# Will this change to a Trainium2 kernel pass its check?

The kernel runs 3 model parts in a row (olmo, olmoed, whisper) on the 8 cores of one Trainium2 chip. It is written with Tile and Bass and kept as a source tree under src/, which a build step joins into one file. The check builds it, runs it in the instruction-level simulator with the race detector on, and compares the outputs with a reference. The source before the change passes.

## The change

~~~diff
--- a/src/common/handover.py
+++ b/src/common/handover.py
@@ -1,14 +1,17 @@
 from src.common.isa import ALU, CORES
 def rows_to_all(k, rows, x):
     k.ex.swap(x[:], rows, "x", repeat="R (t b) c -> S (R t) (b c)", sizes={"b": 8})
-def sums_to_all(k, y, halves):
-    k.ex.swap(halves[:], y[:], "y", repeat="R p f -> S p R f")
-def add_halves(k, halves, x):
+def sums_to_all(k, y, halves, rows):
+    k.ex.swap(halves[0:rows], y[0:rows], "y", repeat="R p f -> S p R f")
+def sums_to_rank0(k, y, halves, rows):
+    k.nc.gpsimd.tensor_copy(halves[rows:, 0], y[rows:])
+    k.ex.to_rank0(halves[rows:], "y_rest")
+def add_halves(k, halves, x, ms, rows):
     die, w = CORES // 2, halves.shape[2]
-    add = lambda m: k.nc.vector.tensor_tensor(out=x[:, w * m : w * (m + 1)], in0=halves[:, m], in1=halves[:, die + m], op=ALU.add)
-    return [add(m) for m in range(die)][0]
-def store_slots(k, out, slots):
-    store(k, out.rearrange("(r t) (b c) -> (t b) r c", r=CORES, b=8), slots)
+    add = lambda m: k.nc.vector.tensor_tensor(out=x[rows, w * m : w * (m + 1)], in0=halves[rows, m], in1=halves[rows, die + m], op=ALU.add)
+    return [add(m) for m in ms]
+def store_slots(k, out, slots, queue=None):
+    store(k, out.rearrange("(r t) (b c) -> (t b) r c", r=CORES, b=8), slots, queue)
 def store(k, out, rows, queue=None):
     (queue or k.nc.scalar).dma_start(out=out, in_=rows)
 
--- a/src/common/products.py
+++ b/src/common/products.py
@@ -10,7 +10,8 @@
     for n, copy in enumerate(copies(k, letters)):
         ps, cols = bank(n), slice(width * n, width * (n + 1))
         product(ps[:], cols)
-        copy(out[:, cols], ps[:])
+        last = copy(out[:, cols], ps[:])
+    return last
 def transposes(k, ps, blocks, ident=None):
     for j, block in enumerate(blocks):
         k.nc.tensor.transpose(ps[:, j], block, k.c.ident[:] if ident is None else ident)
--- a/src/olmo/plan.py
+++ b/src/olmo/plan.py
@@ -25,8 +25,8 @@
         "y_own1": ([P, YW], F32),
         "ssq_all0": ([2 * CORES, P], F32),
         "ssq_all1": ([2 * CORES, P], F32),
+        "mix_all1": ([P, CORES, H, P],),
         "mix_all0": ([P, CORES, H, P],),
-        "mix_all1": ([P, CORES, H, P],),
     },
     sets=("ssq0", "ssq1", "mix0", "mix1"),
     reuse={
--- a/src/olmo/stages.py
+++ b/src/olmo/stages.py
@@ -127,8 +127,8 @@
     norm_and_add(k, 0, 2, k.tile("rows0", [P, CW])[:])
     rows_to_all(k, k.rows0[:], next_x)
     sent = k.ex.let_go(k.rows0[0:1, 0:1])
-    gate_up(k, 1, range(2, 6))
-    for t in range(6, 14):
+    gate_up(k, 1, range(2, 9))
+    for t in range(9, 14):
         k.fill.add(gate_up, k, 1, (t,))
     k.fill.add(second_hidden, k)
     down_units(k, 1, (6, 7), copies(k, "ADAD"))
--- a/src/olmoed/loads.py
+++ b/src/olmoed/loads.py
@@ -52,7 +52,7 @@
 def attention_loads(k):
     return [x for n in ("w_q", "w_k", "w_v") for x in head_loads(k, n)] + out_loads(k)
 def expert_loads(k):
-    return gate_up_loads(k, 0, ("w_gate",), (2, 3)) + gate_up_loads(k, 0, ("w_up",))
+    return gate_up_loads(k, 0, ("w_gate",), (2, 3)) + gate_up_loads(k, 1, ("w_up",), (0, 1, 2))
 def late_expert_loads(k):
-    return gate_up_loads(k, 0, ("w_gate",), (0, 1)) + gate_up_loads(k, 1, ("w_gate", "w_up"))
+    return gate_up_loads(k, 0, ("w_gate",), (0, 1)) + gate_up_loads(k, 1, ("w_up",), (3,)) + gate_up_loads(k, 1, ("w_gate",))
 
--- a/src/olmoed/outproj.py
+++ b/src/olmoed/outproj.py
@@ -4,8 +4,9 @@
 def send_partial_rows(k):
     part = k.tile("part", [T, D], area="out", at=0)
     product = lambda ps, cols: contract(k, ps, lambda h: k.mixT[:, h], lambda h: k.w_o[h][:, cols], range(HL))
-    column_blocks(k, part, 512, "DADA", lambda n: k.turn([T, 512]), product)
+    last = column_blocks(k, part, 512, "DADA", lambda n: k.turn([T, 512]), product)
     k.ex.swap(k.parts, part[:], "parts", rearrange="R (S a) f -> S (R a) f")
+    return last
 def send_residual_rows(k):
     rows = k.tile("x2_rows", [TR * STEP, D], area="out", at=0)
     terms = [(t[:].rearrange("p a i -> p (a i)"), src) for t, src in ((k.own, k.x), (k.rowsel, k.parts))]
--- a/src/olmoed/plan.py
+++ b/src/olmoed/plan.py
@@ -24,12 +24,12 @@
     "cols": Span("rest", 38.75, 1),
 }
 TURN = (0, 1, 2, 3)
-TURN_LATER = (2, 3, 4, 0, 1)
+TURN_LATER = (4, 0, 1, 2, 3)
 BANK = {"warm": 5, "sums0": 6, "sums1": 7}
 def receive(k, before):
     k.st_every = before.ssq_all[0]
     k.parts, k.x2, k.x2_tile = flat(before.y_all1), flat(before.mix_all0), before.mix_all0
     k.hid_all = k.parts.rearrange("p (r f) -> p r f", r=TEAM)
 OVERFLOW = Phase("over_c", {"over_every": ([128, CORES, F],)}, sets=("over",))
-SUMS = Phase("hidden", {"halves": ([T, CORES, DT],)}, sets=("y",))
+SUMS = Phase("hidden", {"halves": ([T, CORES, DT],)}, sets=("y", "y_rest"))
 
--- a/src/olmoed/stages.py
+++ b/src/olmoed/stages.py
@@ -6,7 +6,7 @@
 from src.olmoed.config import DC, F, T
 from src.olmoed.constants import own_tokens, spread_expert_gain, spread_gates, spread_input_gain
 from src.olmoed.experts import exchange_hidden, gate_up_half, gather_tokens, hidden, token_rms
-from src.olmoed.loads import down_loads, expert_loads
+from src.olmoed.loads import down_loads, expert_loads, gate_up_loads, late_expert_loads
 from src.olmoed.plan import TURN_LATER
 from src.olmoed.outproj import send_partial_rows, send_residual_rows
 from src.olmoed.qkv import input_rms, project, transpose_x
@@ -32,22 +32,23 @@
     value_rows(k)
     k.fill.emit(2)
     raw_scores(k)
-    k.fill.emit(7)
-    k.banks.take_turns(TURN_LATER)
-    loads = expert_loads(k)
-    k.stream(loads)
+    k.stream(expert_loads(k))
+    k.fill.emit(3)
     norm_factors(k)
-    k.fill.emit(3)
     attend(k)
 def partial_rows(k):
-    send_partial_rows(k)
-    k.fill.emit(3)
+    sent = send_partial_rows(k)
+    k.fill.emit(1)
+    k.banks.take_turns(TURN_LATER)
+    k.stream(gate_up_loads(k, 0, ("w_up",)), behind=sent)
+    k.fill.emit(4)
     spread_gates(k)
     spread_expert_gain(k)
     assign_slots(k)
     slots_on_partitions(k)
     count_tokens(k)
     k.fill.drain()
+    k.stream(late_expert_loads(k))
 def finished_rows(k):
     send_residual_rows(k)
 def experts(k):
--- a/src/schedule.py
+++ b/src/schedule.py
@@ -1,4 +1,4 @@
-from src.common.handover import add_halves, store, store_slots, sums_to_all
+from src.common.handover import add_halves, store, store_slots, sums_to_all, sums_to_rank0
 from src.common.isa import P
 from src.olmo import plan as olmo_plan
 from src.olmo import stages as olmo_stages
@@ -12,14 +12,12 @@
 from src.whisper import loads as whisper_loads
 from src.whisper import plan as whisper_plan
 from src.whisper import stages as whisper_stages
-from src.whisper.masks import masks_on_pool
-from src.whisper.vectors import vector_tiles
+from src.whisper.config import T as TEXT
 def run(olmo, olmoed, whisper):
-    for k in (olmoed, whisper):
-        k.tile("x", [P, D], area="x")
+    olmoed.tile("x", [P, D], area="x")
     run_olmo(olmo, olmoed)
     run_olmoed(olmo, olmoed, whisper)
-    run_whisper(whisper)
+    run_whisper(olmo, olmoed, whisper)
 def run_olmo(olmo, olmoed):
     with olmo.ex.phase(olmo_plan.PHASE, [*olmo_plan.PHASE.tiles(olmo), olmoed.x]):
         olmo_stages.start(olmo)
@@ -41,26 +39,31 @@
         olmoed_stages.partial_rows(olmoed)
         olmoed.stream(olmoed_loads.late_expert_loads(olmoed))
         olmoed_stages.finished_rows(olmoed)
-        store(olmo, olmo.out[0:P, :], olmoed.x[:])
         olmo_stages.last_rows(olmo)
         olmoed_stages.experts(olmoed)
 def run_olmoed(olmo, olmoed, whisper):
-    store_slots(olmo, olmo.out[P:, :], olmo.out_all)
     overflow(olmoed)
-    with olmoed.ex.phase(olmoed_plan.SUMS, olmoed_plan.SUMS.tiles(olmoed)):
-        masks_on_pool(whisper)
-        vector_tiles(whisper)
+    shared = olmoed_plan.SUMS.tiles(olmoed)
+    olmoed.nc.gpsimd.memset(olmoed.halves[TEXT:, 1:], 0.0)
+    with olmoed.ex.phase(olmoed_plan.SUMS, shared):
+        whisper_stages.prepare(whisper)
         whisper.stream(whisper_loads.first_loads(whisper))
         down(olmoed)
-        sums_to_all(olmoed, olmoed.y, olmoed.halves)
-    arrived = add_halves(olmoed, olmoed.halves, whisper.x)
-    whisper.stream(whisper_loads.input_loads(whisper), behind=arrived)
-    store(olmoed, olmoed.out[:, :], whisper.x[:])
-def run_whisper(whisper):
+        sums_to_all(olmoed, olmoed.y, olmoed.halves, TEXT)
+        whisper_stages.start(whisper)
+        whisper.tile("x", [P, D], area="x")
+        *_, first = add_halves(olmoed, olmoed.halves, whisper.x, range(3), slice(0, TEXT))
+        whisper.stream(whisper_loads.input_loads(whisper), behind=first)
+        sums_to_rank0(olmoed, olmoed.y, olmoed.halves, TEXT)
+    add_halves(olmoed, olmoed.halves, whisper.x, (3,), slice(0, TEXT))
+    add_halves(olmoed, olmoed.halves, whisper.x, range(4), slice(TEXT, P))
+def run_whisper(olmo, olmoed, whisper):
     with whisper.ex.phase(whisper_plan.PHASE, whisper_stages.receive_buffers(whisper)):
-        whisper_stages.start(whisper)
         whisper_stages.self_attention_half(whisper)
         whisper_stages.cross_attention_half(whisper)
+        store(olmo, olmo.out[0:P, :], olmoed.x[:], whisper.nc.sync)
+        store_slots(olmo, olmo.out[P:, :], olmo.out_all, whisper.nc.sync)
+        store(olmoed, olmoed.out[:, :], whisper.x[:], whisper.nc.sync)
         whisper_stages.last_half(whisper)
     store(whisper, whisper.out[:, :], whisper.recf[:].rearrange("t r c -> t (r c)"), whisper.nc.sync)
 
--- a/src/whisper/layernorm.py
+++ b/src/whisper/layernorm.py
@@ -2,9 +2,7 @@
 from src.common.norms import inv_rms
 from src.common.products import keep_warm, transposes
 from src.whisper.config import COLS, D, EPS, KT, PAD, T
-from src.whisper.masks import build_perm
 from src.whisper.plan import PLAN
-from src.whisper.vectors import gain_bias_evac, gain_bias_rows
 EVAC = (("D", (0, 1, 2)), ("A", (3, 4)), ("D", (5, 6, 7)), ("A", (8, 9)))
 READY = (0, 3, 1, 4, 2, 5, 8, 6, 9, 7)
 def rstd_of(k, mv, tag):
@@ -39,11 +37,9 @@
         v.bn_stats(st[:, i, :], x[:, 320 * i:320 * (i + 1)])
     v.bn_aggr(mv[:], st[:])
     rstd = rstd_of(k, mv, "a")
-    build_perm(k)
     h = k.tile("h_a", [T, D], area="act")
     v.tensor_scalar(h[:], x, mv[:, 0:1], rstd[:], ALU.subtract, ALU.mult)
-    [gb] = gain_bias_evac(k, "a", gain_bias_rows(k, "a", "k0"))
-    return transpose_h(k, h, gb, k.perm[:], "a")
+    return transpose_h(k, h, k.gb_a, k.perm[:], "a")
 def residual_payload(k, ps, tag):
     pay = k.tile("pay_" + tag, [T, 86], F32, "act_m")
     pb = pay[:].bitcast(BF)[:, 0:COLS]
--- a/src/whisper/plan.py
+++ b/src/whisper/plan.py
@@ -6,8 +6,8 @@
     "early": Span("mid", 0, 64),
     "later": Span("low"),
     "act": Span("turn", 12),
-    "act_m": Span("turn", 0, 12),
-    "x": Span("rest", 0, 4),
+    "act_m": Span("turn", 0, 8),
+    "x": Span("turn", 8, 4),
     "const": Span("rest", 4, 4),
     "act_c": Span("rest", 8, 14),
     "recv": Span("rest", 22),
@@ -29,7 +29,7 @@
     sets=("mix", "x1", "maxima", "outputs", "mixA", "mixB", "x2", "down0", "down1", "rows"),
 )
 PLAN = {
-    "warm0": 6, "warm_a": 3, "qkvw": 4, "e3w": 14, "e4w": 17, "e5w": 2, "ln_m": 4,
+    "warm0": 26, "warm_a": 3, "qkvw": 4, "e3w": 14, "e4w": 17, "e5w": 2, "ln_m": 4,
     "e1": 14, "e2": 18, "ln_c": 3, "cq": 2, "per_pair": 2,
     "rescale_at": 5,
     "piece": 1280,
--- a/src/whisper/stages.py
+++ b/src/whisper/stages.py
@@ -6,31 +6,36 @@
 from src.whisper.cross_kv import CrossKV
 from src.whisper.layernorm import ln_gathered, ln_input
 from src.whisper.loads import down_loads, query_loads, value_loads
-from src.whisper.masks import copy_x_own, fills_on_pool, finish_masks
+from src.whisper.masks import build_perm, copy_x_own, fills_on_pool, finish_masks, masks_on_pool
 from src.whisper.mlp import mlp
 from src.whisper.plan import PHASE, PLAN
 from src.whisper.self_attn import project_qkv, self_attention, self_output
+from src.whisper.vectors import gain_bias_evac, gain_bias_rows, vector_tiles
 def receive_buffers(k):
     shared = PHASE.tiles(k)
     for t, n in ((k.recs_f, 3), (k.recmA, 1), (k.recmB, 2)):
         k.nc.gpsimd.memset(t[:, 8 * n * HALF:], 0.0)
     k.recs = k.recs_f[:, 0:24 * HALF].rearrange("p (r c) -> p r c", r=8)
     k.recd = (k.recd0[:], k.recd1[:])
-    k.nc.vector.memset(k.recf[:], 0.0)
+    k.nc.gpsimd.memset(k.recf[:, 1:], 0.0)
     return shared
+def prepare(k):
+    k.maps("gates")
+    masks_on_pool(k)
+    vector_tiles(k)
+    k.side = Side(k, "const")
+    build_perm(k)
+    finish_masks(k)
 def start(k):
     k.fill = Fill()
-    k.maps("gates")
-    k.nc.scalar.preload_act_table_set("natural_log_exp_and_others")
-    k.side = Side(k, "const")
+    keep_warm(k, PLAN["warm0"], "S1")
+    k.gb_a = gain_bias_evac(k, "a", gain_bias_rows(k, "a", "k0"))[0]
+def self_attention_half(k):
+    hT = ln_input(k)
     copy_x_own(k)
     fills_on_pool(k)
-    keep_warm(k, PLAN["warm0"], "S1")
     k.kv = CrossKV(k)
-def self_attention_half(k):
-    hT = ln_input(k)
     keep_warm(k, PLAN["warm_a"], "S1")
-    finish_masks(k)
     qkv = project_qkv(k, hT)
     keep_warm(k, PLAN["qkvw"], "S1", 256)
     self_attention(k, *qkv)
~~~

## Review

The change moves expert loads, splits the last exchange of sums, and moves the whisper tile x to another span. Where does the change put x beside act_m and the receive buffers?

~~~text
$ cat -n src/whisper/plan.py | sed -n '1,40p'
1	from src.common.arena import Span
2	from src.common.exchange import Phase
3	from src.common.isa import F32
4	from src.whisper.config import COLS, GH, HALF, PAD, T
5	AREAS = {
6	    "early": Span("mid", 0, 64),
7	    "later": Span("low"),
8	    "act": Span("turn", 12),
9	    "act_m": Span("turn", 0, 12),
10	    "x": Span("rest", 0, 4),
11	    "const": Span("rest", 4, 4),
12	    "act_c": Span("rest", 8, 14),
13	    "recv": Span("rest", 22),
14	}
15	EARLY = ("w_k", "w_v", "w_q", "w_ck", "w_cq", "w_o")
16	BANK = {"k0": 0, "k1": 1, "k2": 2, "t0": 3, "S0": 4, "S0a": 4, "S0b": 5, "S1": 6, "S1a": 6, "S1b": 7}
17	PHASE = Phase(
18	    "recv",
19	    {
20	        **{name: ([128, n * (8 * HALF + PAD)],) for name, n in (("recs_f", 3), ("recmA", 1), ("recmB", 2))},
21	        "rec1": ([T, 8, 86], F32),
22	        "mrec": ([T, GH], F32),
23	        "orec": ([128, GH, HALF],),
24	        "rec2": ([T, 8, 86], F32),
25	        "recd0": ([T, 8, COLS // 2],),
26	        "recd1": ([T, 8, COLS // 2],),
27	        "recf": ([T, 8, COLS],),
28	    },
29	    sets=("mix", "x1", "maxima", "outputs", "mixA", "mixB", "x2", "down0", "down1", "rows"),
30	)
31	PLAN = {
32	    "warm0": 6, "warm_a": 3, "qkvw": 4, "e3w": 14, "e4w": 17, "e5w": 2, "ln_m": 4,
33	    "e1": 14, "e2": 18, "ln_c": 3, "cq": 2, "per_pair": 2,
34	    "rescale_at": 5,
35	    "piece": 1280,
36	    "kv_order": "T00 T01 T10 T11 T20 T21 K00 T30 K01 T31 K02 K03 T40 K04 T41 K05 K06 T50 K07 T51 K08 K09 "
37	                "K10 K11 K12 K13 K14 K15 K16 K17 K18 K19 H0 H2 H4 H6 H8 "
38	                "V00 V01 V10 V11 V20 V21 V30 V31 V40 V41 V50 V51",
39	    "v_evac": "AAADDD",
40	}
~~~

The whisper x now spans KiB 136 to 140 and act_m shrinks to 128 to 136; const sits at 172 to 176, act_c at 176 to 190, recv from 190. Hazards: (a) late stores of olmoed.x and olmo.out_all, (b) whisper x against an olmoed tile. Where does olmoed place its tiles?

~~~text
$ cat -n src/olmoed/plan.py | sed -n '1,34p'
1	from src.common.arena import Span
2	from src.common.exchange import Phase
3	from src.common.isa import CORES
4	from src.olmo.plan import flat
5	from src.olmoed.config import DT, F, T, TEAM
6	AREAS = {
7	    "gu0": Span("low"),
8	    "attn": Span("high"),
9	    "gu1": Span("mid", 0, 64, over=("attn",)),
10	    "const": Span("const", 5.75, 2.25),
11	    "early": Span("low", 0, 16, over=("gu0",)),
12	    "xT": Span("turn", 0, 4),
13	    "junk": Span("turn", 12, 4),
14	    "rows": Span("turn", 20, 4),
15	    "hidden": Span("turn", 0, 12, over=("xT",)),
16	    "over_a": Span("turn", 12, over=("junk", "rows")),
17	    "over_c": Span("turn", 0, 12, over=("xT", "hidden")),
18	    "tail": Span("turn", 12, over=("junk", "rows", "over_a")),
19	    "x": Span("rest", 0, 4),
20	    "slots": Span("rest", 22.5, 3.5),
21	    "out": Span("rest", 26, 4),
22	    "over_b": Span("rest", 26, 12.75, over=("out",)),
23	    "late": Span("rest", 26, 12.75, over=("out", "over_b")),
24	    "cols": Span("rest", 38.75, 1),
25	}
26	TURN = (0, 1, 2, 3)
27	TURN_LATER = (2, 3, 4, 0, 1)
28	BANK = {"warm": 5, "sums0": 6, "sums1": 7}
29	def receive(k, before):
30	    k.st_every = before.ssq_all[0]
31	    k.parts, k.x2, k.x2_tile = flat(before.y_all1), flat(before.mix_all0), before.mix_all0
32	    k.hid_all = k.parts.rearrange("p (r f) -> p r f", r=TEAM)
33	OVERFLOW = Phase("over_c", {"over_every": ([128, CORES, F],)}, sets=("over",))
34	SUMS = Phase("hidden", {"halves": ([T, CORES, DT],)}, sets=("y",))
~~~

The same two hazards stand: where does olmo place out_all and its receive buffers, and what does the reversed order of mix_all0 and mix_all1 move?

~~~text
$ cat -n src/olmo/plan.py | sed -n '1,43p'
1	from src.common.arena import Span
2	from src.common.exchange import Phase
3	from src.common.isa import BF, CORES, F32, P
4	from src.olmo.config import CW, H, YW
5	AREAS = {
6	    "gate_up": Span("low"),
7	    "attn": Span("mid", 0, 12),
8	    "down": Span("mid", over=("attn",)),
9	    "x": Span("high", 0, 8),
10	    "xT": Span("high", 8, 8),
11	    "rope": Span("high", 16, 14),
12	    "rows": Span("high", 30, 2),
13	    "over": Span("turn"),
14	    "const": Span("const", 4.5, 1.25),
15	    "recv": Span("rest", 4, 18.5),
16	    "small": Span("rest", 30),
17	}
18	GU_BANKS = ((0, 1, 2, 3), (4, 5, 6, 7))
19	PHASE = Phase(
20	    "recv",
21	    {
22	        "y_all0": ([P, CORES, YW], F32),
23	        "y_all1": ([P, CORES, YW], F32),
24	        "y_own0": ([P, YW], F32),
25	        "y_own1": ([P, YW], F32),
26	        "ssq_all0": ([2 * CORES, P], F32),
27	        "ssq_all1": ([2 * CORES, P], F32),
28	        "mix_all0": ([P, CORES, H, P],),
29	        "mix_all1": ([P, CORES, H, P],),
30	    },
31	    sets=("ssq0", "ssq1", "mix0", "mix1"),
32	    reuse={
33	        "y0": "ssq0", "sums": "ssq0", "rows1": "ssq0", "y1": "ssq1", "part1": "ssq1",
34	        "part0": "mix0", "parts": "mix0", "hidden": "mix0", "x": "mix1", "x2": "mix1",
35	    },
36	)
37	def flat(t):
38	    t = t[:].rearrange("p r c -> p (r c)").bitcast(BF) if len(t.shape) == 3 else t[:].rearrange("p r h t -> p (r h t)")
39	    return t[:, 0 : CORES * CW]
40	def receive_again(k):
41	    k.part_all = [flat(k.mix_all0), flat(k.y_all0)]
42	    k.out_all = k.mix_all1[:].rearrange("p r h t -> p r (h t)")
43	DEPTH = 4
~~~

The same hazards stand, and (c) is the new order of expert loads: where does each load of gate and up weights lie, and over which older tiles?

~~~text
$ cat -n src/olmoed/loads.py | sed -n '1,57p'
1	from src.common.rope import angle_load
2	from src.common.stream import Load, as_row, by_partition
3	from src.olmoed.config import D, DC, DT, F, HL, KT, X, XC, XT
4	def small_load(k):
5	    ins = k.ins
6	    k.maps("w", "wd")
7	    k.tile("g_a_rows", [16, 2, 8, 8], area="rows")
8	    k.tile("gate_rows", [16, 8, X], area="rows")
9	    k.tile("g_m_rows", [16, 4, 8, 4], area="rows")
10	    k.tile("gqk_row", [1, 2, DC], area="rows")
11	    return Load(
12	        (k.g_a_rows, ins["g_a"].rearrange("(h a j f) -> a h j f", h=2, a=16, j=8)),
13	        *angle_load(k, "rows", 1).parts,
14	        (k.gate_rows, ins["gates"].rearrange("(a j) f -> a j f", a=16)),
15	        *((k.gqk_row, k.gqk_row[:, i], as_row(ins[g])) for i, g in enumerate(("g_qn", "g_kn"))),
16	        (k.g_m_rows, ins["g_m"].rearrange("(b a j f) -> a b j f", b=4, a=16, j=8)),
17	    )
18	def block_loads(k, tiles, src, area, at=None, step=0):
19	    out = []
20	    for n, name in enumerate(tiles):
21	        shape = list(src.shape)[1:]
22	        out.append(Load((k.tile(name, shape, area=area, at=None if at is None else at + step * n), src[n])))
23	    return out
24	def gate_up_loads(k, c, names, experts=range(XC)):
25	    loads = []
26	    for n in names:
27	        for e in experts:
28	            src = k.ins[n][e].rearrange("(b p j) f -> b p j f", b=4, j=4)[2 * c : 2 * c + 2]
29	            tiles = [f"{n}{e}_{2 * c + h}" for h in range(2)]
30	            loads += block_loads(k, tiles, src, f"gu{c}", 8 * e + 32 * (n == "w_up"), 4)
31	            k.w |= {(n, e, 2 * c + h): getattr(k, t) for h, t in enumerate(tiles)}
32	    return loads
33	def down_loads(k):
34	    loads = []
35	    for x in range(XT):
36	        src = by_partition(k.ins["w_down"][x])
37	        n = 4 if x < XT - 1 else 2
38	        for i in range(0, 4, n):
39	            t = k.tile(f"wd{x}_{i}", [128, n, DT], area="gu0", at=4 * x + i)
40	            loads.append(Load((t, src[:, i : i + n])))
41	            for j in range(n):
42	                k.wd[x, i + j] = t[:, j]
43	    return loads
44	def head_loads(k, name):
45	    tiles = [f"{name}_{h}" for h in range(2)]
46	    loads = block_loads(k, tiles, k.ins[name].rearrange("(h p i) n -> h p i n", h=2, i=8), "attn")
47	    setattr(k, name, [getattr(k, t)[:, i] for t in tiles for i in range(8)])
48	    return loads
49	def out_loads(k):
50	    k.w_o = [k.tile(f"w_o{h}", [128, D], area="attn") for h in range(HL)]
51	    return [Load((t, k.ins["w_o"][128 * h : 128 * h + 128, :])) for h, t in enumerate(k.w_o)]
52	def attention_loads(k):
53	    return [x for n in ("w_q", "w_k", "w_v") for x in head_loads(k, n)] + out_loads(k)
54	def expert_loads(k):
55	    return gate_up_loads(k, 0, ("w_gate",), (2, 3)) + gate_up_loads(k, 0, ("w_up",))
56	def late_expert_loads(k):
57	    return gate_up_loads(k, 0, ("w_gate",), (0, 1)) + gate_up_loads(k, 1, ("w_gate", "w_up"))
~~~

Olmoed w_up of half 1 for experts 0 to 2 lies at KiB 96 to 120, inside attn; late_expert_loads is streamed twice, in partial_rows and in src/schedule.py. Hazard (d): fill items may still read olmo weights in low. Which items does olmo add to fill, and in what order?

~~~text
$ cat -n src/olmo/stages.py | sed -n '70,146p'
70	    probs_T(k, 0)
71	    send_mix(k, 0)
72	    query_or_key(k, "k", 1, range(13, KT))
73	    send_statistics(k, 1)
74	    values(k, 1)
75	def output_projection(k):
76	    act, dve = copies(k, "AD")
77	    k.x2T = [k.tile(f"x2T{i}", [P, KT, P], area="over", at=4 * i) for i in range(NT)]
78	    o_project(k, 0)
79	    k.stream(k.gu_loads[5:], behind=k.ex.let_go(k.ys[0][0:1, 0:1]), depth=DEPTH)
80	    qk_scales(k, 1)
81	    kh, qh = scale_keys(k, 1), scale_queries(k, 1)
82	    x_part(k, 0)
83	    open_scores(k, 1)
84	    heads_T(k, kh, k.kT, 1, 3, dve)
85	    heads_T(k, qh, k.qT, 1, 0, act)
86	    scores(k, 1)
87	    softmax_tiles(k, 1)
88	    for h in range(H):
89	        maxima(k, 1, h)
90	        exps(k, 1, h)
91	    for h in range(H):
92	        probabilities(k, 1, h)
93	    probs_T(k, 1)
94	    send_mix(k, 1)
95	    k.stream(k.down_loads, depth=DEPTH)
96	    late_constants(k)
97	def hidden(k):
98	    y_norm(k, 0)
99	    y_part(k, 0)
100	    gate_up_open(k, 0)
101	    gate_up(k, 0, range(0, 9))
102	    o_project(k, 1)
103	    load_own_rows(k)
104	    gate_up(k, 0, range(9, 11))
105	    x_part(k, 1)
106	    gate_up(k, 0, range(11, 14))
107	    k.nc.scalar.preload_act_table_set("silu_and_others")
108	    finish_hidden(k, 0, range(14, KT))
109	    k.nc.scalar.preload_act_table_set("natural_log_exp_and_others")
110	    for i in range(NT):
111	        k.ex.send(k.y_own[i][:], k.ys[i][:], "part0", rearrange="R (S t) c -> S (t R) c")
112	def first_sums(k):
113	    k.tile("late", [P, 4, CW], F32, area="over", at=24)
114	    k.part = [[k.tile(f"part{i}_{n}", [P, 512], area="over", at=12 + 4 * i + n) for n in range(4)] for i in range(NT)]
115	    down_by_arrival(k, 0, (0, 1, 2, 3), copies(k, "ADAD"))
116	    k.ex.arrive("part0")
117	    return k.ex.let_go(*(t[0:1, 0:1] for t in k.part[0]))
118	def first_rows(k, next_x):
119	    y_norm(k, 1)
120	    y_part(k, 1)
121	    gate_up_open(k, 1)
122	    gate_up(k, 1, range(0, 1))
123	    square_rows(k, fold_partials(k, 0, 1), 0)
124	    own_sums(k, 0, 0)
125	    own_rows(k, 0)
126	    gate_up(k, 1, (1,))
127	    norm_and_add(k, 0, 2, k.tile("rows0", [P, CW])[:])
128	    rows_to_all(k, k.rows0[:], next_x)
129	    sent = k.ex.let_go(k.rows0[0:1, 0:1])
130	    gate_up(k, 1, range(2, 6))
131	    for t in range(6, 14):
132	        k.fill.add(gate_up, k, 1, (t,))
133	    k.fill.add(second_hidden, k)
134	    down_units(k, 1, (6, 7), copies(k, "ADAD"))
135	    return sent
136	def second_hidden(k):
137	    k.nc.scalar.preload_act_table_set("silu_and_others")
138	    finish_hidden(k, 1, range(14, KT))
139	    k.nc.scalar.preload_act_table_set("natural_log_exp_and_others")
140	def last_rows(k):
141	    k.ex.arrive("part1")
142	    own_sums(k, 1, 5)
143	    own_rows(k, 1)
144	    square_rows(k, fold_partials(k, 1, 5), 1)
145	    norm_and_add(k, 1, 5, k.out_all[:, 0, :])
146	    k.ex.to_rank0(k.out_all, "rows1")
~~~

Hazard (e): banks 4 to 7 stay with gu1 until second_hidden; TURN names 0 to 3 only, so (e) closes for attention. Hazard (d) stands: at which offsets in low do the olmo gate and up weights lie?

~~~text
$ cat -n src/olmo/loads.py | sed -n '1,42p'
1	from src.common.isa import P
2	from src.common.place import own
3	from src.common.rope import angle_load
4	from src.common.stream import Load, as_row
5	from src.olmo.config import CW, D, E, F, KT, NT, TOK
6	from src.olmo.plan import DEPTH
7	def gain_load(k):
8	    k.tile("gain_row", [1, 3, CW], area="rows")
9	    k.tile("gm8", [8, CW])
10	    parts = [(k.gain_row, k.gain_row[:, j, :], as_row(k.ins[m])) for j, m in enumerate(("g_qn", "g_kn", "g_a2"))]
11	    return Load(*parts, (k.gm8, k.ins["g_m2"].rearrange("(b c) -> b c", b=8)), queue=k.nc.scalar)
12	def first_loads(k):
13	    k.x = [k.tile(f"x{i}", [P, D], area="x") for i in range(NT)]
14	    x_loads = [Load((t, k.ins["x"][i * P : (i + 1) * P, :])) for i, t in enumerate(k.x)]
15	    k.w, w_loads = {}, []
16	    for n, m in enumerate(("w_q", "w_k", "w_v")):
17	        src, k.w[m] = k.ins[m].rearrange("(h p k) n -> h p k n", p=P, k=8), {}
18	        for h in range(2):
19	            t = k.tile(f"{m}{h}", [P, 8, CW], area="over", at=8 * n + 4 * h)
20	            w_loads.append(Load((t, src[h])))
21	            k.w[m] |= {8 * h + j: t[:, j, :] for j in range(8)}
22	    small = [gain_load(k), angle_load(k, "over", NT, at=24)]
23	    k.stream([x_loads[0], *small, *w_loads[:4], x_loads[1], w_loads[4]], depth=DEPTH + len(small))
24	    return w_loads[5:]
25	def o_loads(k):
26	    return [Load((k.tile("wo", [P, KT, CW], area="over", at=24), k.ins["w_o"].rearrange("(h e) n -> e h n", e=E)))]
27	def ffn_loads(k):
28	    k.wgu, k.wgu_tile, k.gu_loads = {}, {}, []
29	    views = [k.ins[m].rearrange("(r p i) n -> p r i n", p=P, i=2) for m in ("w_gate", "w_up")]
30	    cuts = (0, 1, 2, 3, 4, 5, 6, 8)
31	    for lo, hi in zip(cuts, cuts[1:]):
32	        for j in range(2):
33	            t = k.tile(f"w{'gu'[j]}{lo}", [P, hi - lo, 2, F], area="gate_up")
34	            k.gu_loads.append(Load((t, views[j][:, lo:hi, :, :])))
35	            for r in range(lo, hi):
36	                k.wgu[j, r], k.wgu_tile[j, r] = t[:, r - lo, :, :], t
37	    k.wd = [k.tile(f"wd{q}", [P, 2, D], area="down") for q in range(4)]
38	    src = k.ins["w_down"].rearrange("(k p) n -> p k n", p=P)
39	    k.down_loads = [Load((t, t[:, j], src[:, 2 * q + j, :])) for q, t in enumerate(k.wd) for j in range(2)]
40	def load_own_rows(k):
41	    rows = k.ins["x"].rearrange("(i r) d -> r i d", i=NT)[own(k, TOK), :, :]
42	    k.stream.now(k.tile("xown", [P, NT, CW])[:], rows.rearrange("t i (b c) -> (t b) i c", b=8), k.nc.scalar)
~~~

Which constants does the olmo config file define?

~~~text
$ grep -rnE = src/olmo/config.py
2:T = 256
3:NT = T // P
4:D = 2048
5:KT = D // P
6:CW = D // CORES
7:H = 2
8:E = 128
9:F = 1024
10:FT = F // P
11:TOK = P // CORES
12:EPS = 1e-06
13:SM_SCALE = 0.088388348
14:YC = CW // 2
15:YW = YC + 2
~~~

Olmo gate_up tiles hold t 4 to 7 at KiB 16 to 32, all used before the new stream, so hazard (d) closes there. The sizes of the whisper layer remain open: which values do T, D, COLS, HALF, PAD and GH take there?

~~~text
$ grep -rnE = src/whisper/config.py
2:T = 96
3:D = 1280
4:KT = 10
5:KEYS = 768
6:NKT = 6
7:COLS = 160
8:GH = 5
9:PAIR_AT = (0, 128, 192)
10:HALF = 48
11:HID = 640
12:EPS = 1e-5
13:PAD = 32
~~~

Hazards (a) and (b) stand: which lines put tiles into act_m and out_all?

~~~text
$ grep -rnE 'k\.x\b|out_all|\.halves|nc\.sync|act_m|k\.turn =|def turn|natural_log|preload_act|xrow|Side\(|class Side' src
src/olmoed/experts.py:26:    nc.scalar.preload_act_table_set("silu_and_others")
src/olmoed/overflow.py:17:    nc.scalar.preload_act_table_set("natural_log_exp_and_others")
src/olmoed/outproj.py:11:    terms = [(t[:].rearrange("p a i -> p (a i)"), src) for t, src in ((k.own, k.x), (k.rowsel, k.parts))]
src/olmoed/attention.py:21:def turn_heads(k, i):
src/olmoed/qkv.py:9:        transposes(k, ps, [k.x[:, 1024 * (q // 2) + 4 * (q % 2) + j : 1024 * (q // 2 + 1) : 8] for j in range(4)])
src/olmoed/qkv.py:13:    sum_squares(k, k.rstd[:], k.x[:], k.tile("sq_junk", [T, D], area="junk")[:])
src/whisper/cross_attn.py:121:    nc.vector.tensor_tensor(k.tile("x2", [T, COLS], F32, "act_m")[:], yps[0:T, 0:COLS], k.x1r[:], ALU.add)
src/whisper/stages.py:24:    k.nc.scalar.preload_act_table_set("natural_log_exp_and_others")
src/whisper/stages.py:25:    k.side = Side(k, "const")
src/whisper/masks.py:31:    k.nc.scalar.copy(k.tile("x_own", [T, COLS], area="act")[:], k.x[0:T, own(k, COLS)])
src/whisper/mlp.py:23:    nc.scalar.preload_act_table_set("gelu_apprx_tanh_and_others")
src/whisper/plan.py:9:    "act_m": Span("turn", 0, 12),
src/whisper/self_attn.py:82:    x1 = k.tile("x1", [T, COLS], F32, "act_m")
src/whisper/layernorm.py:16:    flat = k.tile("hT_" + tag, [128, KT * T + PAD], area="act_m" if tag == "m" else "act")
src/whisper/layernorm.py:36:    v, x = k.nc.vector, k.x[0:T, 0:D]
src/whisper/layernorm.py:48:    pay = k.tile("pay_" + tag, [T, 86], F32, "act_m")
src/whisper/layernorm.py:54:    xb, rest = k.tile("xb_" + tag, [T, COLS], area="act_m"), k.tile("xr_" + tag, [T, COLS], F32, "act_m")
src/whisper/layernorm.py:64:    h = k.tile("h_" + tag, [T, D], area="act_m" if tag == "m" else "act")
src/schedule.py:48:    store_slots(olmo, olmo.out[P:, :], olmo.out_all)
src/schedule.py:55:        sums_to_all(olmoed, olmoed.y, olmoed.halves)
src/schedule.py:56:    arrived = add_halves(olmoed, olmoed.halves, whisper.x)
src/schedule.py:65:    store(whisper, whisper.out[:, :], whisper.recf[:].rearrange("t r c -> t (r c)"), whisper.nc.sync)
src/common/place.py:9:class Side:
src/common/stream.py:27:                queue = load.queue or self.nc.sync
src/common/program.py:34:    def turn(self, shape, dtype=F32):
src/olmo/stages.py:23:    k.nc.scalar.preload_act_table_set("natural_log_exp_and_others")
src/olmo/stages.py:107:    k.nc.scalar.preload_act_table_set("silu_and_others")
src/olmo/stages.py:109:    k.nc.scalar.preload_act_table_set("natural_log_exp_and_others")
src/olmo/stages.py:137:    k.nc.scalar.preload_act_table_set("silu_and_others")
src/olmo/stages.py:139:    k.nc.scalar.preload_act_table_set("natural_log_exp_and_others")
src/olmo/stages.py:145:    norm_and_add(k, 1, 5, k.out_all[:, 0, :])
src/olmo/stages.py:146:    k.ex.to_rank0(k.out_all, "rows1")
src/olmo/plan.py:42:    k.out_all = k.mix_all1[:].rearrange("p r h t -> p r (h t)")
src/olmo/loads.py:13:    k.x = [k.tile(f"x{i}", [P, D], area="x") for i in range(NT)]
src/olmo/loads.py:14:    x_loads = [Load((t, k.ins["x"][i * P : (i + 1) * P, :])) for i, t in enumerate(k.x)]
src/olmo/qkv.py:21:        identity_products(k, ps, [k.x[i][:, channels(4 * q + j)] for j in range(4)])
src/olmo/oproj.py:26:        identity_products(k, ps, blocks(lambda r: k.x[i][:, r * CW : (r + 1) * CW], q), last=False)
~~~

The grep shows seven tile calls on act_m in six lines, and the span shrinks from 12 to 8 KiB. Hazard (f) is whether they still fit. With which tags do the callers of residual_payload and ln_gathered run, and which other lines place tiles in act_c, where out_all now lies?

~~~text
$ grep -rnE 'residual_payload|ln_gathered|ln_input|transpose_h|act_c|layer_norm|"x1"|manual_schedule|TileContext|Schedule' src
src/main.py:23:        with tc.manual_schedule():
src/whisper/cross_attn.py:6:from src.whisper.layernorm import READY, residual_payload
src/whisper/cross_attn.py:54:    A = k.tile("A", [128, GH, T], F32, "act_c")
src/whisper/cross_attn.py:59:    pT = k.tile("pT_c", [128, NKT, GH * T], area="act_c")
src/whisper/cross_attn.py:119:    pay = residual_payload(k, yps[0:T, 0:COLS], "2")
src/whisper/stages.py:7:from src.whisper.layernorm import ln_gathered, ln_input
src/whisper/stages.py:31:    hT = ln_input(k)
src/whisper/stages.py:42:    hT = ln_gathered(k, k.rec1, k.gb_c, k.perm[:], "c")
src/whisper/stages.py:50:    mlp(k, ln_gathered(k, k.rec2, k.gb_m, k.c.ident[0:T, 0:T], "m"))
src/whisper/mlp.py:21:    hid = k.tile("hid", [128, 5 * T + PAD], area="act_c")
src/whisper/mlp.py:34:        part = k.tile(f"part{h}", [T, 8, COLS // 2], area="act_c")
src/whisper/plan.py:12:    "act_c": Span("rest", 8, 14),
src/whisper/plan.py:29:    sets=("mix", "x1", "maxima", "outputs", "mixA", "mixB", "x2", "down0", "down1", "rows"),
src/whisper/self_attn.py:6:from src.whisper.layernorm import residual_payload, split_residual
src/whisper/self_attn.py:80:    pay = residual_payload(k, yps[0:T, 0:COLS], "1")
src/whisper/self_attn.py:81:    k.ex.swap(k.rec1[:], pay[:], "x1", repeat=GATHER)
src/whisper/self_attn.py:82:    x1 = k.tile("x1", [T, COLS], F32, "act_m")
src/whisper/layernorm.py:14:def transpose_h(k, h, gb, perm, tag):
src/whisper/layernorm.py:35:def ln_input(k):
src/whisper/layernorm.py:46:    return transpose_h(k, h, gb, k.perm[:], "a")
src/whisper/layernorm.py:47:def residual_payload(k, ps, tag):
src/whisper/layernorm.py:58:def ln_gathered(k, rec, gb, perm, tag):
src/whisper/layernorm.py:66:    return transpose_h(k, h, gb, perm, tag)
~~~

The act_m tiles sum to 1984+2560+2*352+320+2*640+640 = 7488 bytes, within 8192, so (f) closes. Now out_all spans KiB 172 plus 10432 to 14528, over tiles of act_c, yet its store comes later. Hazard (a) stands: between which lines of src/whisper/cross_attn.py are A and pT_c written?

~~~text
$ cat -n src/whisper/cross_attn.py | sed -n '40,119p'
40	    k.ex.to_pair(swapped, "maxima", [k.mrec[:]])
41	    k.tile("mb", [T, GH], area="const")
42	    k.gates["maxima"] = nc.vector.tensor_copy(k.mb[:], mloc[:])
43	    return diagonals(k, k.nident[:], k.mb, "diag_c")
44	def rescale(k):
45	    v = k.nc.vector
46	    theirs, top, a = k.tile("mb_r", [T, GH], area="const"), k.tile("top", [T, GH], F32, "const"), k.tile("a", [T, GH], F32, "const")
47	    v.tensor_copy(theirs[:], k.mrec[:])
48	    v.tensor_tensor(top[:], k.mb[:], theirs[:], ALU.max)
49	    v.tensor_tensor(top[:], k.mb[:], top[:], ALU.subtract)
50	    exponents(k, a[:], top[:])
51	    d = diagonals(k, k.c.ident[0:T, 0:T], a, "diag_a")
52	    ps = k.bank("t0", name="a_ps")
53	    k.nc.tensor.matmul(ps[:, 0:480], k.c.ones[0:T, :], d[:].rearrange("q h t -> q (h t)"), start=True, stop=True)
54	    A = k.tile("A", [128, GH, T], F32, "act_c")
55	    k.nc.scalar.copy(A[:], ps[:, 0:480].rearrange("p (h t) -> p h t", h=GH))
56	    return A
57	def weigh_frames(k, diag):
58	    nc, QB, KTp = k.nc, k.QB, k.kv.KTp
59	    pT = k.tile("pT_c", [128, NKT, GH * T], area="act_c")
60	    ol = k.bank("k2", name="ol_ps")
61	    dg = diag[:].rearrange("q h t -> q (h t)")
62	    def scores(t):
63	        st = k.bank(("S0a", "S0b", "S1a", "S1b")[t % 4], name="st_ps")
64	        nc.tensor.matmul(st[:, 0:480], k.c.ones[0:T, :], dg, start=True, stop=False)
65	        for p in range(3):
66	            cols, q = slice(2 * T * p, min(2 * T * (p + 1), 5 * T)), QB[:, p, p // 2:, :].rearrange("d s t -> d (s t)")
67	            nc.tensor.matmul(st[:, cols], KTp[:, p, 128 * t:128 * t + 128], q, start=False, stop=(p == 2))
68	        exponents(k, pT[:, t, :], st[:, 0:480])
69	    def weighted(t):
70	        k.kv.need_values(t)
71	        for h in range(GH):
72	            nc.tensor.matmul(ol[:, T * h:T * h + T], k.Vaug[:, t, h, :], pT[:, t, T * h:T * h + T],
73	                             start=(t == 0 and h == 0), stop=(t == NKT - 1 and h == GH - 1), skip_group_check=True)
74	    for t in range(NKT):
75	        scores(t)
76	        k.fill.emit(1)
77	        if t >= 2:
78	            weighted(t - 2)
79	        if t == PLAN["rescale_at"]:
80	            A = rescale(k)
81	    weighted(NKT - 2)
82	    weighted(NKT - 1)
83	    return ol[:, 0:480].rearrange("p (h t) -> p h t", h=GH), A
84	def cross_attention(k, diag):
85	    v = k.nc.vector
86	    o5, A = weigh_frames(k, diag)
87	    k.fill.drain()
88	    oth, own = k.tile("oth", [128, GH, HALF], area="act"), k.tile("own", [128, GH, HALF], F32, "act")
89	    v.tensor_tensor(oth[:], o5[:, :, HALF:T], A[:, :, HALF:T], ALU.mult)
90	    k.ex.to_pair([(k.orec[:], oth[:])], "outputs", [k.orec[:]])
91	    v.tensor_tensor(own[:], o5[:, :, 0:HALF], A[:, :, 0:HALF], ALU.mult)
92	    osum, rl = k.tile("osum", [128, GH, HALF], F32, "act"), k.tile("rl_c", [64, GH, HALF], F32, "act")
93	    parts = (slice(0, 2), slice(2, GH))
94	    for hs in parts:
95	        v.tensor_tensor(osum[:, hs, :], own[:, hs, :], k.orec[:, hs, :], ALU.add)
96	    for hs in parts:
97	        for _ in inverse_ln(k, rl[:, hs, :], osum[64:128, hs, :]):
98	            pass
99	    for h in range(2):
100	        v.tensor_tensor(k.mixA[64 * h:64 * h + 64, :], osum[0:64, h, :], rl[:, h, :], ALU.mult)
101	    k.ex.swap(k.recmA[:, 0:8 * HALF].rearrange("p (r t) -> p r t", r=8), k.mixA[:], "mixA", repeat=GATHER)
102	    mixB = k.mixB[:].rearrange("p t b -> p b t")
103	    v.tensor_tensor(mixB[0:64, :, :], osum[0:64, 2::2, :], rl[:, 2::2, :], ALU.mult)
104	    v.tensor_tensor(mixB[64:128, 0, :], osum[0:64, 3, :], rl[:, 3, :], ALU.mult)
105	    k.ex.swap(k.recmB[:, 0:16 * HALF].rearrange("p (r c) -> p r c", r=8), k.mixB[:].rearrange("p t b -> p (t b)"), "mixB", repeat=GATHER)
106	def cross_output(k):
107	    nc = k.nc
108	    keep_warm(k, PLAN["e3w"], "S1")
109	    yps = k.bank("t0", name="y2_ps")
110	    y, at = yps[:, 0:COLS], [(g, b) for g in range(4) for b in range(3)]
111	    open_with_bias(k, y, "b_co")
112	    bias = lambda i: k.bcv[:, 4 * at[i][1] + at[i][0]:4 * at[i][1] + at[i][0] + 1].to_broadcast([128, 128])
113	    contract(k, y, bias, lambda i: k.w_co[:, *at[i], :], range(len(at)), first=False, last=False)
114	    nc.tensor.matmul(y, k.c.ident[0:T, :], k.x1b[:], start=False, stop=False)
115	    contract(k, y, lambda g: k.recmA[:, T * g:T * g + 128], lambda g: k.w_co[:, g, 0, :], range(4), first=False, last=False)
116	    rest = [(g, b) for g in range(4) for b in range(2)]
117	    mixB = lambda i: k.recmB[:, 2 * T * rest[i][0] + rest[i][1]:2 * T * rest[i][0] + rest[i][1] + 255:2]
118	    contract(k, y, mixB, lambda i: k.w_co[:, rest[i][0], 1 + rest[i][1], :], range(len(rest)), first=False)
119	    pay = residual_payload(k, yps[0:T, 0:COLS], "2")
~~~

PT_c is allocated before A, so it takes bytes 0 to 5760 of act_c and A 5760 to 7680; A meets out_all at 6336. A waits for the later sync store. Hazard (a) stands: down_loads, ahead on sync, may wait past A. Hazard (g): which stream loads the gb rows that the moved gain_bias_rows reads?

~~~text
$ cat -n src/whisper/loads.py | sed -n '1,40p'
1	from src.common.stream import Load, by_partition, weight_load
2	from src.whisper.config import COLS, D, HID, KT
3	from src.whisper.plan import EARLY, PLAN
4	from src.whisper.vectors import gb_parts, row_parts, vbias_parts
5	def weight(k, name, piece=None):
6	    return weight_load(k, name, "early" if name in EARLY else "later", piece)
7	def audio(k, tiles, piece=None):
8	    for t in tiles:
9	        k.mem_raw[t] = k.tile(f"mem_raw{t}", [128, D], area="early")
10	    return Load(*((k.mem_raw[t], k.ins["mem"][128 * t:128 * t + 128, :]) for t in tiles), piece=piece)
11	def out_parts(k, name):
12	    src = k.ins[name][:, :].rearrange("(g c) n -> c g n", g=4)
13	    t = k.tile(name, [128, 4, 3, COLS], area="early" if name in EARLY else "later")
14	    k.nc.gpsimd.memset(t[64:128, :, 2, :], 0.0)
15	    cuts = ((t[:, :, 0, :], 0, 128), (t[:, :, 1, :], 128, 256), (t[0:64, :, 2, :], 256, 320))
16	    return [(t, out, src[lo:hi, :, :]) for out, lo, hi in cuts]
17	def first_loads(k):
18	    k.maps("mem_raw")
19	    return [Load(*gb_parts(k, "a"), *row_parts(k, "b_k", "b_v", "b_q", "b_o")), weight(k, "w_k")]
20	def input_loads(k):
21	    return [
22	        weight(k, "w_v"),
23	        weight(k, "w_q"),
24	        Load(*gb_parts(k, "cm"), *row_parts(k, "b_cq", "b_co", "b_down"), *vbias_parts(k)),
25	        weight(k, "w_ck"),
26	        audio(k, (0,)),
27	        audio(k, (1,)),
28	        audio(k, (2,)),
29	        Load(*out_parts(k, "w_o")),
30	        audio(k, (3, 4), piece=PLAN["piece"]),
31	    ]
32	def query_loads(k):
33	    return [audio(k, (5,), piece=PLAN["piece"]), weight(k, "w_cq", piece=PLAN["piece"])]
34	def value_loads(k):
35	    t, src = k.tile("w_up", [128, KT, HID], area="later"), by_partition(k.ins["w_up"])
36	    up = [(t, t[:, i:i + 2, :], src[:, i:i + 2, :]) for i in range(0, KT, 2)]
37	    return [weight(k, "w_cv"), Load(*up, *out_parts(k, "w_co"))]
38	def down_loads(k):
39	    k.w_down = [k.tile(f"w_down{j}", [128, D], area="later") for j in range(5)]
40	    return [Load(*((t, k.ins["w_down"][128 * j:128 * j + 128, :]) for j, t in enumerate(k.w_down)))]
~~~

Gb_a loads come with first_loads, so (g) closes. Down_loads take names of their own in later, apart from w_up and w_co, so sync likely reaches the stores without waiting for A. Not read: library internals of to_rank0 on 32 rows, and lane counts for the repeated loads. What does the check return?

## Verdict

1. The change moves expert loads, banks, late stores, whisper x, and the last exchange.
2. Weights: src/olmoed/loads.py puts w_up of half 1, experts 0 to 2, at KiB 96 to 120, over w_q, w_k, w_v, which are projected before raw_scores. Gate 2 and 3 at 16 to 32 lie over olmo t 4 to 7, done by gate_up(range(2, 9)). Half 0 w_up follows second_hidden, item 6 of the fill, emitted at 2+3+1.
3. Banks: gu1 keeps 4 to 7 until second_hidden; attention takes TURN 0 to 3, and bank 4 joins after it.
4. late_expert_loads runs twice; the second writes the same bytes under the same tags, so it likely costs only time.
5. act_m sums to 7488 bytes of 8192; x at KiB 136 to 140 clears halves at 128 to 136.
6. Heaviest risk: out_all starts at 172 KiB + 10432, which is act_c byte 6336, inside A (5760 to 7680), and its store is written later. A waits for a store on another engine, sync; the loads ahead of it have their own bytes and gates earlier than A, so no cycle shows.
7. The last 32 rows go to rank 0 with slots 1 onward cleared before the phase and y_rest of their own.
8. Open: to_rank0 on 32 rows, lane counts and the release of out_all in the library. Weighed as likely sound: passes.

Forecast: passes.

## The check

~~~text
tile_stack_olmo_olmoed_whisper.py: 49 modules, 2277 lines
Relative error of output 0 in the simulator: 4.606e-03
Relative error of output 1 in the simulator: 5.827e-03
Relative error of output 2 in the simulator: 6.940e-03
1 passed
~~~

## What the pass rests on

The check passed, so the choices held, though the pass does not show which wait mattered. Banks 4 to 7 belong to gu1 until second_hidden, and TURN_LATER now starts at bank 4. What happens if the switch to TURN_LATER comes before norm_factors again, while second_hidden is still in the fill?

In src/olmoed/stages.py the switch to TURN_LATER comes after k.fill.emit(1), which emits second_hidden, the last reader of the gu1 banks 4 to 7. That order keeps attention on banks 0 to 3. With the switch before norm_factors, its matmuls take bank 4, whose tile gu1 is still to be accumulated and read. The tensor engine issues in written order, so these matmuls wait for second_hidden, whose own matmuls stand behind them. Tile's scheduler should find the cycle at the build.

~~~diff
--- a/src/olmoed/stages.py
+++ b/src/olmoed/stages.py
@@ -34,12 +34,12 @@
     raw_scores(k)
     k.stream(expert_loads(k))
     k.fill.emit(3)
+    k.banks.take_turns(TURN_LATER)
     norm_factors(k)
     attend(k)
 def partial_rows(k):
     sent = send_partial_rows(k)
     k.fill.emit(1)
-    k.banks.take_turns(TURN_LATER)
     k.stream(gate_up_loads(k, 0, ("w_up",)), behind=sent)
     k.fill.emit(4)
     spread_gates(k)
~~~

The build should stop with a deadlock reported by Tile's scheduler: the tile ps on bank 4 for norm_factors likely waits for the gu1 bank to be released, and second_hidden stands later on the tensor engine.

~~~text
tile_stack_olmo_olmoed_whisper.py: 49 modules, 2277 lines
E   concourse.bass_interp.DeadlockException: Deadlock detected!
E   Tile w_up2_0_1947 (needed by I-5093, InstRemoteWaitInc from src/common/stream.py:25) is waiting for a slot of tag 'w_up2_0_49152' of pool 'arena' (bufs=1); live tiles on the bytes of that tag's free slots: wg6_318.
E   Tile ps_b4_1825 (needed by I-1826, InstMatmult from src/olmoed/attention.py:37) is waiting for a slot of tag 'ps_b4' (without tag= or offset=, a tile's tag is its name) of pool 'banks' (bufs=1); live tiles on the bytes of that tag's free slots: gu1_b4_1356.
E   If tiles on the same bytes must be live at the same time, give one of them other bytes, for example with offset= or a larger ring window.
Core 0 deadlocked waiting for tile slot w_up2_0_1947 (space=SB, bytes=524288, tag=Some("w_up2_0_49152_arena_95")) in I-5093
Core 0 deadlocked waiting for tile slot ps_b4_1825 (space=PSUM, bytes=262144, tag=Some("ps_b4_banks_98")) in I-1826
(cores stuck: [0]; every core's waits and its program are in check.log)
1 failed
~~~

## Why

The changed kernel passed, with three outputs compared. In src/olmoed/stages.py, partial_rows emits second_hidden, the sixth fill item, with k.fill.emit(1) and only then calls take_turns(TURN_LATER), whose first bank is 4. Until then attention takes banks 0 to 3, while the gu1 tiles hold 4 to 7. With only that call moved before norm_factors, Tile's scheduler stopped the build: ps_b4, needed by the matmul at src/olmoed/attention.py line 37, waited for a slot where gu1_b4 was live, and second_hidden, which finishes gu1, was written later. The runs do not isolate the moved loads, the late stores or the y_rest exchange. In the two versions that passed, second_hidden was emitted before the turns switched to a list with bank 4; in the failed one, the switch came first.

Read before the verdict: src/whisper/plan.py:1-40, src/olmoed/plan.py:1-34, src/olmo/plan.py:1-43, src/olmoed/loads.py:1-57, src/olmo/stages.py:70-146, src/olmo/loads.py:1-42, src/whisper/cross_attn.py:40-119, src/whisper/loads.py:1-40.
